# Will this change to a Trainium2 kernel pass its check?

The kernel runs 3 model parts in a row (aimv2, helium, llama1b) on the 8 cores of one Trainium2 chip. It is written with Tile and Bass and kept as a source tree under src/, which a build step joins into one file. The check builds it, runs it in the instruction-level simulator with the race detector on, and compares the outputs with a reference. The source before the change passes.

## The change

~~~diff
--- a/src/common/stream.py
+++ b/src/common/stream.py
@@ -1,15 +1,13 @@
 RING = 12
-WINDOW = 3
+WINDOW = 4
 class Stream:
     def __init__(self, tc):
         self.tc, self.nc = tc, tc.nc
         self.ring = [tc.alloc_semaphore(f"load{i}") for i in range(RING)]
         self.total = [0] * RING
         self.next = 0
-    def trickle(self, name, loads, after=()):
-        self.load(name, loads, after=after, window=WINDOW)
-    def load(self, name, loads, queue="sync", after=(), window=0):
-        done, count, engine = {}, {}, getattr(self.nc, queue)
+    def load(self, name, loads, queue="sync", after=()):
+        done, count, engine, window = {}, {}, getattr(self.nc, queue), WINDOW if after else 0
         with self.tc.tile_critical(name=name, done=done):
             if after:
                 engine.keepalive_nop([engine.lower_ap(t[:]) for t in after])
--- a/src/helium/loads.py
+++ b/src/helium/loads.py
@@ -1,17 +1,17 @@
 from src.common.stream import pieces
 from src.common.types import P
 from src.helium.config import HEADS
-def load_front(k, b, half):
+def load_front(k, b, half, after):
     ins, loads = k.ins, []
     w, first = ((b.wqkv, 0), (b.wtwin, 1024))[half]
     for c, n, name in ((0, HEADS * P, "helium_w_q"), (HEADS * P, P, "helium_w_k"), (HEADS * P + P, P, "helium_w_v")):
         src = ins[name][first : first + 1024, :].rearrange("(k p) c -> p k c", p=P)
-        loads += pieces(w, w[:, :, c : c + n], src, 512 // n)
+        loads += pieces(w, w[:, :, c : c + n], src, 1024 // n)
     if half:
         for raw, name in ((b.cosn, "helium_cos"), (b.sinn, "helium_sin")):
             loads.append((raw, raw[:], ins[name][:, :].rearrange("(t p) c -> p t c", p=P)))
-    k.stream.trickle("load_helium", loads)
-def load_back(k, b):
+    k.stream.load("load_helium", loads, after=after)
+def load_back(k, b, after):
     src = k.ins["helium_w_o"][:, :].rearrange("(k p) c -> p k c", p=P)
-    k.stream.trickle("load_helium_o", pieces(b.wo, b.wo[:], src, 2))
+    k.stream.load("load_helium_o", pieces(b.wo, b.wo[:], src, 4), after=after)
 
--- a/src/llama1b/loads.py
+++ b/src/llama1b/loads.py
@@ -1,20 +1,20 @@
 from src.common.stream import pieces
 from src.common.types import P
 from src.llama1b.config import FIRST, HEAD, HEADS, KT, SEQS
-def load_cache(k, c, which):
+def load_cache(k, c, which, after):
     tensor, name = {"k": (c.kc, "llama1b_k_past"), "v": (c.vc, "llama1b_v_past")}[which]
     src = k.ins[name][:, 0, :, :].rearrange("b (p t) e -> p b t e", p=P)
-    k.stream.trickle("load_cache", pieces(tensor, tensor[:], src, 2))
-def load_front(k, c):
+    k.stream.load("load_cache", pieces(tensor, tensor[:], src, 4), after=after)
+def load_front(k, c, after):
     ins, loads = k.ins, []
     for first, n, name in ((0, HEADS * HEAD, "q"), (HEADS * HEAD, HEAD, "k"), ((HEADS + 1) * HEAD, HEAD, "v")):
         src = ins[f"llama1b_w_{name}"][:, :].rearrange("(k p) c -> p k c", p=P)
         for w, tiles in ((c.wqkv[0], slice(0, FIRST)), (c.wqkv[1], slice(FIRST, KT))):
-            loads += pieces(w, w[:, :, first : first + n], src[:, tiles, :], 512 // n)
+            loads += pieces(w, w[:, :, first : first + n], src[:, tiles, :], 1280 // n)
     for raw, name in ((c.cosn, "cos"), (c.sinn, "sin")):
         loads.append((raw, raw[:], ins[f"llama1b_{name}"][0:1, :].to_broadcast([SEQS, 32])))
-    k.stream.trickle("load_llama1b", loads)
-def load_back(k, c):
+    k.stream.load("load_llama1b", loads, after=after)
+def load_back(k, c, after):
     src = k.ins["llama1b_w_o"][:, :].rearrange("(k p) c -> p k c", p=P)
-    k.stream.trickle("load_llama1b_o", pieces(c.wo, c.wo[:], src, 2))
+    k.stream.load("load_llama1b_o", pieces(c.wo, c.wo[:], src, 4), after=after)
 
--- a/src/llama1b/qkv.py
+++ b/src/llama1b/qkv.py
@@ -10,15 +10,19 @@
         pool.add(g.tensor_scalar(c.sinf[:, i, :], c.sinn[:], sign, None, ALU.mult))
     k.give(pool.add(g.memset(c.spread[:], 0.0)), "llama tables")
     pool.over(c.cosn, c.sinn, c.cosf, c.sinf, c.spread)
-def products(k, c):
+def products(k, c, part):
     nc, bank = k.nc, k.bank[BANK]
-    k.take(k.pe, BANK)
-    k.pe.wait(c.at["gained"])
-    n = k.pe.add(matmul.accumulate(nc, bank[0:SEQS, 0:COLUMNS], [(c.xg[:, i, :], c.w_tile(i)) for i in range(KT)]))
-    k.pe.over(c.xg, *c.wqkv)
-    k.act.wait(n, c.at["rooted"])
-    c.at["raw"] = k.give(k.act.add(nc.scalar.activation(c.raw[:], bank[0:SEQS, 0:COLUMNS], ACT.Copy, scale=c.r[:])), BANK)
-    k.act.over(bank, c.r, c.raw)
+    if part == 0:
+        k.take(k.pe, BANK)
+        k.pe.wait(c.at["gained"])
+    tiles = range(part * KT // 2, (part + 1) * KT // 2)
+    pairs = [(c.xg[:, i, :], c.w_tile(i)) for i in tiles]
+    n = k.pe.add(matmul.accumulate(nc, bank[0:SEQS, 0:COLUMNS], pairs, start=part == 0, stop=part == 1))
+    k.pe.over(c.xg, *c.wqkv, bank)
+    if part:
+        k.act.wait(n, c.at["rooted"])
+        c.at["raw"] = k.give(k.act.add(nc.scalar.activation(c.raw[:], bank[0:SEQS, 0:COLUMNS], ACT.Copy, scale=c.r[:])), BANK)
+        k.act.over(bank, c.r, c.raw)
 def rotate(k, c):
     nc, dve = k.nc, k.dve
     heads = c.raw[:, 0 : N * HEAD].rearrange("b (h s e) -> b h s e", h=N, s=2)
--- a/src/schedule.py
+++ b/src/schedule.py
@@ -55,14 +55,13 @@
         (a_norm.scale, a, 2), (a_qkv.gains, a, dve, range(2)),
         (warm, 7, 3), (a_norm.turn, a, 2), (a_norm.copy, a, 2, act), (a_norm.turn, a, 3), (a_norm.copy, a, 3, dve), (warm, 7, 2),
         (a_loads.load_rest, a),
-        (h_loads.load_front, b, 0),
+        (h_loads.load_front, b, 0, []),
         (a_qkv.gains, a, act, (2, 3)), (a_qkv.gains, a, dve, range(4, 8)),
         (a_qkv.products, a),
         (a_qkv.copies, a),
         CUT,
         (consts.rest,),
         CUT,
-        (h_loads.load_front, b, 1), (h_loads.load_back, b), (l_loads.load_cache, c, "k"), (l_loads.load_cache, c, "v"),
     ]
 def aimv2(k, a, b, c):
     t1, t2, t3, t0 = 1, 2, 3, 0
@@ -79,14 +78,13 @@
         gain(k.dve, a.wg, range(3, 8)), gain(k.act, a.wu, range(2)), (o, a, t3), (o_send, a, t3),
         gain(k.dve, a.wu, range(4, 8)), gain(k.act, a.wu, range(2, 4)),
         CUT, (gains.turn, 7, 2), CUT, (warm, 4, 3),
-        (sq, a, t1, k.dve), (u, a, t1, 0), (sums, a, t1), (roots, a, t1), (o, a, t0), (o_send, a, t0), (u, a, t1, 1), (act, a, t1),
-        (sq, a, t2, k.dve), (u, a, t2, 0), (sums, a, t2), (turn, a, t1), (roots, a, t2), (u, a, t2, 1), (act, a, t2),
-        (down, a, t1), (a_down.send, a, t1), (sq, a, t3, k.dve), (h_weights.add_up, b, (0, 1)),
-        (u, a, t3, 0), (sums, a, t3), (turn, a, t2), (roots, a, t3), (u, a, t3, 1), (act, a, t3), (down, a, t2), (a_down.send, a, t2),
-        (h_weights.add_up, b, (2, 3, 4)), (warm, 2, 4),
-        (a_fold.run, a, t1), (a_fold.send, a, t1), (turn, a, t3), (h_weights.add_up, b, (5, 6)), (down, a, t3), (a_down.send, a, t3),
-        (h_weights.add_up, b, (7,)), (h_weights.angles, b), (warm, 3, 8),
-        (l_loads.load_front, c), (l_loads.load_back, c),
+        (sq, a, t1, k.dve), (h_loads.load_front, b, 1, [a.sq[1]]), (h_loads.load_back, b, [a.sq[1]]),
+        (u, a, t1, 0), (sums, a, t1), (roots, a, t1), (o, a, t0), (o_send, a, t0), (u, a, t1, 1), (act, a, t1),
+        (sq, a, t2, k.dve), (u, a, t2, 0), (sums, a, t2), (roots, a, t2), (warm, 2, 1), (turn, a, t1), (warm, 2, 1),
+        (down, a, t1), (a_down.send, a, t1), (u, a, t2, 1), (act, a, t2), (sq, a, t3, k.act), (h_weights.add_up, b, (0, 1)),
+        (u, a, t3, 0), (sums, a, t3), (roots, a, t3), (turn, a, t2), (down, a, t2), (a_down.send, a, t2), (h_weights.add_up, b, (2, 3)),
+        (a_fold.run, a, t1), (a_fold.send, a, t1), (u, a, t3, 1), (h_weights.add_up, b, (4, 5, 6)), (h_weights.angles, b), (act, a, t3),
+        (h_weights.add_up, b, (7,)), (warm, 2, 4),
     ]
 def helium(k, a, b, c):
     u, act, turn, down, sq, sums, roots = a_up.products, a_up.activate, a_up.turn, a_down.run, a_up.squares, a_up.sums, a_up.roots
@@ -101,16 +99,17 @@
     scores, weights = h_att.scores, h_att.weights
     keys = l_cache.steps(k, c)
     return [
-        *front(0), (sq, a, t0, k.act), (a_fold.run, a, 2), (a_fold.send, a, 2),
-        (sums, a, t0), (roots, a, t0), *rotate(0), (u, a, t0, 0),
-        (scores, b, 0, 0), (scores, b, 0, 1), (a_fold.rows, a, 1), (a_fold.rows, a, 2),
-        (weights, b, 0, 0), (weights, b, 0, 1), (warm, 3, 2), *mix(0),
-        (a_fold.run, a, t3), (a_fold.send, a, t3), (u, a, t0, 1), (act, a, t0), *front(1), (turn, a, t0), (a_fold.rows, a, t3),
+        *front(0)[:1], (l_loads.load_cache, c, "k", [b.sq[0]]), (l_loads.load_front, c, [b.sq[0]]), (l_loads.load_cache, c, "v", [b.sq[0]]),
+        *front(0)[1:], (turn, a, t3), *rotate(0), (down, a, t3), (a_down.send, a, t3),
+        (scores, b, 0, 0), (scores, b, 0, 1), (a_fold.run, a, 2), (a_fold.send, a, 2), (sq, a, t0, k.act),
+        (weights, b, 0, 0), (weights, b, 0, 1), (warm, 2, 1), *mix(0),
+        (sums, a, t0), (roots, a, t0), (u, a, t0, 0), (a_fold.rows, a, 1), (a_fold.rows, a, 2), (u, a, t0, 1), (act, a, t0),
+        *front(1), (a_fold.run, a, t3), (a_fold.send, a, t3), (turn, a, t0), (a_fold.rows, a, t3),
         (warm, 2, 2),
         (h_project.run, b, 0), (l_enter.pick, b, c), (l_enter.send, c),
         *rotate(1), (down, a, t0), (a_down.send, a, t0), (scores, b, 1, 0), (scores, b, 1, 1), *keys[:2],
         (weights, b, 1, 0), (weights, b, 1, 1), *mix(1),
-        (l_enter.gain, c), (l_enter.sums, c), (l_enter.roots, c), *keys[2:], (l_qkv.products, c), (l_outputs.send_early, a, b), (l_outputs.store_early, a, b),
+        (l_enter.gain, c), (l_loads.load_back, c, [c.xg]), (l_qkv.products, c, 0), (l_enter.sums, c), (l_enter.roots, c), (l_qkv.products, c, 1), *keys[2:], (l_outputs.send_early, a, b), (l_outputs.store_early, a, b),
         (l_qkv.tables, c), (h_norm.squares, a, b, 2),
         (l_qkv.rotate, c), *front(2)[1:], (l_scores.spread, c), (h_qkv.swap, b, 2), (h_norm.tables, b, 2),
         (l_scores.scores, c), (h_qkv.values, b, 2), (h_qkv.rotate, b, 2), (h_project.own_columns, a, b, 2),
~~~

## Review

The diff changes load waits, windows, piece sizes and the order of steps, and splits the llama1b products. What does the whole of src/common/stream.py do with the window, the ring of 12 semaphores and the after tiles?

~~~text
$ cat -n src/common/stream.py | sed -n '1,29p'
1	RING = 12
2	WINDOW = 3
3	class Stream:
4	    def __init__(self, tc):
5	        self.tc, self.nc = tc, tc.nc
6	        self.ring = [tc.alloc_semaphore(f"load{i}") for i in range(RING)]
7	        self.total = [0] * RING
8	        self.next = 0
9	    def trickle(self, name, loads, after=()):
10	        self.load(name, loads, after=after, window=WINDOW)
11	    def load(self, name, loads, queue="sync", after=(), window=0):
12	        done, count, engine = {}, {}, getattr(self.nc, queue)
13	        with self.tc.tile_critical(name=name, done=done):
14	            if after:
15	                engine.keepalive_nop([engine.lower_ap(t[:]) for t in after])
16	                done[self.ring[self.next % RING], 16] = [t[:] for t in after]
17	            listed = {(self.next + j) % RING for j in range(len(loads))}
18	            for tensor, dst, src in loads:
19	                i, behind = self.next % RING, (self.next - window) % RING
20	                if window:
21	                    engine.wait_ge(self.ring[behind], count.get(behind, 0 if behind in listed else self.total[behind]))
22	                self.next += 1
23	                count[i] = count.get(i, 0) + 16
24	                self.total[i] += 16
25	                engine.dma_start(dst, src).then_inc(self.ring[i], 16)
26	                done.setdefault((self.ring[i], count[i]), []).append(tensor[:])
27	def pieces(tensor, dst, src, step):
28	    n = dst.shape[1]
29	    return [(tensor, dst[:, i : min(i + step, n)], src[:, i : min(i + step, n)]) for i in range(0, n, step)]
~~~

The stream lines showed a per-load wait on the semaphore window places behind when window is set. The order of steps stands in src/schedule.py. In which order do the first steps stand before the change, and what stands above the lists?

~~~text
$ cat -n src/schedule.py | sed -n '1,80p'
1	from contextlib import ExitStack
2	from src.aimv2 import attention as a_att
3	from src.aimv2 import fold as a_fold
4	from src.aimv2 import loads as a_loads
5	from src.aimv2 import mlp_down as a_down
6	from src.aimv2 import mlp_up as a_up
7	from src.aimv2 import norm as a_norm
8	from src.aimv2 import plan as a_plan
9	from src.aimv2 import project as a_project
10	from src.aimv2 import qkv as a_qkv
11	from src.common import arena, consts, exchange, gains
12	from src.common.core import Core
13	from src.common.play import CUT, play
14	from src.common.warm import warm
15	from src.helium import attention as h_att
16	from src.helium import loads as h_loads
17	from src.helium import norm as h_norm
18	from src.helium import plan as h_plan
19	from src.helium import project as h_project
20	from src.helium import qkv as h_qkv
21	from src.helium import weights as h_weights
22	from src.llama1b import cache as l_cache
23	from src.llama1b import enter as l_enter
24	from src.llama1b import loads as l_loads
25	from src.llama1b import mix as l_mix
26	from src.llama1b import outputs as l_outputs
27	from src.llama1b import plan as l_plan
28	from src.llama1b import project as l_project
29	from src.llama1b import qkv as l_qkv
30	from src.llama1b import scores as l_scores
31	def run(tc, ins, outs):
32	    with ExitStack() as stack:
33	        k = Core(tc, ins, outs, stack)
34	        k.pid = k.nc.gpsimd.partition_id()
35	        a = a_plan.Plan(k.arena)
36	        b = h_plan.Plan(k.arena, a.receive_end)
37	        c = l_plan.Plan(k.arena, b.work_end, b.receive_end)
38	        k.gains = gains.Gains(k.arena, k.consts.end, arena.CONSTS_END)
39	        k.own_slot = (k.nc.vector.partition_id() % 4) * 2
40	        with exchange.opened(tc, a.received + b.received + c.received, 32) as k.exchange, tc.manual_schedule():
41	            play(k, "enter", enter(k, a, b, c))
42	            play(k, "aimv2", aimv2(k, a, b, c))
43	            play(k, "helium", helium(k, a, b, c))
44	def enter(k, a, b, c):
45	    act, dve = k.act, k.dve
46	    return [
47	        (a_loads.load_entry, a),
48	        (consts.first,),
49	        CUT,
50	        (warm, 7, 5), (gains.turn, 7, 1),
51	        CUT,
52	        (a_norm.squares, a, 0, act), (a_norm.squares, a, 1, dve), (a_norm.squares, a, 2, act), (a_norm.squares, a, 3, act),
53	        (a_norm.roots, a, 0, (0,)), (a_norm.scale, a, 0), (a_norm.roots, a, 2, (2, 3)),
54	        (warm, 7, 10), (a_norm.turn, a, 0), (a_norm.copy, a, 0, dve), (warm, 7, 1), (a_norm.turn, a, 1), (a_norm.copy, a, 1, act),
55	        (a_norm.scale, a, 2), (a_qkv.gains, a, dve, range(2)),
56	        (warm, 7, 3), (a_norm.turn, a, 2), (a_norm.copy, a, 2, act), (a_norm.turn, a, 3), (a_norm.copy, a, 3, dve), (warm, 7, 2),
57	        (a_loads.load_rest, a),
58	        (h_loads.load_front, b, 0),
59	        (a_qkv.gains, a, act, (2, 3)), (a_qkv.gains, a, dve, range(4, 8)),
60	        (a_qkv.products, a),
61	        (a_qkv.copies, a),
62	        CUT,
63	        (consts.rest,),
64	        CUT,
65	        (h_loads.load_front, b, 1), (h_loads.load_back, b), (l_loads.load_cache, c, "k"), (l_loads.load_cache, c, "v"),
66	    ]
67	def aimv2(k, a, b, c):
68	    t1, t2, t3, t0 = 1, 2, 3, 0
69	    s, e, w, m, m_send = a_att.scores, a_att.exponents, a_att.weights, a_att.mix, a_att.send
70	    on_dve, on_act = (lambda t: (a_att.copy, a, t, k.dve)), (lambda t: (a_att.copy, a, t, k.act))
71	    o, o_send = a_project.run, a_project.send
72	    gain = lambda lane, w, tiles: (a_up.gains, a, lane, w, tiles)
73	    u, sums, roots, act, turn, down, sq = a_up.products, a_up.sums, a_up.roots, a_up.activate, a_up.turn, a_down.run, a_up.squares
74	    return [
75	        (s, a, t1), (s, a, t2), (s, a, t3), (s, a, t0), (e, a, t1), (e, a, t2), (warm, 4, 2), (w, a, t1), (e, a, t3), (warm, 5, 2),
76	        on_dve(t1), (m, a, t1), (m_send, a, t1), (w, a, t2), (warm, 6, 1), on_act(t2), (e, a, t0), (m, a, t2), (m_send, a, t2),
77	        (w, a, t3), (warm, 5, 2), on_dve(t3), (m, a, t3), (m_send, a, t3), (w, a, t0), (warm, 6, 1), on_act(t0),
78	        (warm, 4, 5), (o, a, t1), (o_send, a, t1), gain(k.dve, a.wg, range(3)), (m, a, t0), (m_send, a, t0), (o, a, t2), (o_send, a, t2),
79	        gain(k.dve, a.wg, range(3, 8)), gain(k.act, a.wu, range(2)), (o, a, t3), (o_send, a, t3),
80	        gain(k.dve, a.wu, range(4, 8)), gain(k.act, a.wu, range(2, 4)),
~~~

The schedule lines showed CUT marks and the play function. How does src/common/play.py turn a list into critical sections, and so where would a load stand in them?

~~~text
$ cat -n src/common/play.py | sed -n '1,21p'
1	CUT = "cut"
2	OUTSIDE = ("send", "store", "load")
3	def play(k, name, steps):
4	    inside, count = [], 0
5	    def flush():
6	        nonlocal count
7	        if inside:
8	            with k.section(f"{name}{count}"):
9	                for fn, *args in inside:
10	                    fn(k, *args)
11	            inside.clear()
12	            count += 1
13	    for step in steps:
14	        if step == CUT:
15	            flush()
16	        elif step[0].__name__.split("__")[-1].startswith(OUTSIDE):
17	            flush()
18	            step[0](k, *step[1:])
19	        else:
20	            inside.append(step)
21	    flush()
~~~

The play lines showed load, send and store steps flush a section. The schedule lines showed Core(tc, ins, outs, stack). How do give and take guard a bank in src/common/core.py?

~~~text
$ cat -n src/common/core.py | sed -n '1,28p'
1	from src.common.arena import Arena
2	from src.common.consts import Consts
3	from src.common.lanes import Lanes
4	from src.common.stream import Stream
5	class Core(Lanes):
6	    def __init__(self, tc, ins, outs, stack):
7	        super().__init__(tc)
8	        self.nc, self.ins, self.outs = tc.nc, ins, outs
9	        self.arena = Arena(tc.nc, stack)
10	        self.bank = self.arena.bank
11	        self.consts = Consts(self.arena, self.touched)
12	        self.stream = Stream(tc)
13	        self.exchange = None
14	        self.held, self.busy = {}, set()
15	    def take(self, lane, *names):
16	        self.wait_for(lane, *names)
17	        for name in names:
18	            if isinstance(name, int):
19	                assert name not in self.busy, f"bank {name} is still in use"
20	                self.busy.add(name)
21	    def wait_for(self, lane, *names):
22	        assert not self.busy & set(names), f"of banks {names} one is still in use"
23	        lane.wait(*(self.held.get(name) for name in names))
24	    def give(self, mark, *names):
25	        for name in names:
26	            self.held[name] = mark
27	            self.busy.discard(name)
28	        return mark
~~~

Give and take hold per-bank marks. The stream lines showed tile_critical with a done map, and waits that take the load's own count on ring semaphores of this load and the running total on the others, so the former look counted from the section's entry. What do the pages in docs/ say about critical sections, their waits and the done map, and on which lines?

~~~text
$ grep -rnE 'critical|done=|keepalive' docs
(library or docs, not printed)
~~~

The grep in docs/ pointed to programming-models/02-tile.md lines 118 to 170 for critical sections and done counts that count from each entry. What do lines 118 to 182 say about ordering, aliases and waits inside the body?

~~~text
$ cat -n docs/trainium-docs/programming-models/02-tile.md | sed -n '116,184p'
(library or docs, not printed)
~~~

The critical section page showed, for sections with done=, that Tile orders accesses at their edges to tensors that alloc_sbuf_tensor_at put on common bytes with distinct names, and that for a semaphore in done= it adds the entry count to the body's own wait_ge and delays the body's increments until the count of the section before is complete. The change reorders the steps that the schedule imports from src/aimv2/mlp_up.py. How do products, sums, roots, activate and turn there take banks?

~~~text
$ cat -n src/aimv2/mlp_up.py | sed -n '1,80p'
1	from src.aimv2.config import EPS, GAIN_M, HID, HIDDEN, KT, STAT, turn_of
2	from src.common import matmul, norms
3	from src.common.arena import wide
4	from src.common.types import ACT, ALU, P
5	GATE, UP, TURN = (4, 6), (5, 7), (0, 1)
6	def gains(k, p, lane, w, tiles):
7	    for i in tiles:
8	        g = k.consts.gains1[:, GAIN_M + i : GAIN_M + i + 1]
9	        if lane is k.act:
10	            n = lane.add(k.nc.scalar.activation(w[:, i, :], w[:, i, :], ACT.Copy, scale=g))
11	        else:
12	            n = lane.add(lane.engine.tensor_scalar(w[:, i, :], w[:, i, :], g, None, ALU.mult))
13	        p.at["gained", id(w), i] = n
14	    lane.over(w)
15	def squares(k, p, t, lane):
16	    x, sq = p.x1R[t], p.sq[t]
17	    if lane is k.act:
18	        inst = k.nc.scalar.activation(sq[:], x[:], ACT.Square)
19	    else:
20	        inst = k.nc.vector.tensor_tensor(sq[:], x[:], x[:], ALU.mult)
21	    p.at["squared", t] = lane.add(inst)
22	    lane.over(x, p.sq[t])
23	def products(k, p, t, part):
24	    nc, i = k.nc, turn_of(t) % 2
25	    gate, up = k.bank[GATE[i]], k.bank[UP[i]]
26	    if part == 0:
27	        k.take(k.pe, GATE[i], UP[i])
28	    for j in range(part * KT // 2, (part + 1) * KT // 2):
29	        one = dict(start=j == 0, stop=j == KT - 1)
30	        k.pe.wait(p.at.get(("gained", id(p.wg), j)), p.at.get(("gained", id(p.wu), j)))
31	        nc.tensor.matmul(gate[:, 0:HIDDEN], p.x1R[t][:, j, :], p.wg[:, j, :], **one)
32	        inst = nc.tensor.matmul(up[:, 0:HIDDEN], p.x1R[t][:, j, :], p.wu[:, j, :], **one)
33	    p.at["multiplied", t] = k.pe.add(inst)
34	    k.pe.over(p.x1R[t], p.wg, p.wu, gate, up)
35	def sums(k, p, t):
36	    number = TURN[turn_of(t) % 2]
37	    bank = k.bank[number]
38	    k.take(k.pe, number)
39	    k.pe.wait(p.at["squared", t])
40	    column = k.consts.stat[:, STAT : STAT + 1]
41	    p.at["summed", t] = k.pe.add(matmul.accumulate(k.nc, bank[:, 0:1], [(p.sq[t][:, j, :], column) for j in range(KT)]))
42	    k.pe.over(p.sq[t], bank)
43	def roots(k, p, t):
44	    nc, number = k.nc, TURN[turn_of(t) % 2]
45	    bank = k.bank[number]
46	    k.dve.wait(p.at["summed", t])
47	    n = k.give(k.dve.add(norms.add_eps(nc.vector, p.mean[t][:], bank[:, 0:1], 4 * EPS)), number)
48	    k.dve.over(bank)
49	    k.pool.wait(n)
50	    n = p.at["rooted", t] = k.pool.add(norms.inverse_root(k, p.rh[t][:], p.mean[t][:]))
51	    k.pool.over(p.mean[t])
52	    k.dve.wait(n)
53	    p.at["halved", t] = k.dve.add(norms.twice_square(nc, p.c[t][:], p.rh[t][:]))
54	    k.dve.over(p.rh[t], p.c[t])
55	def activate(k, p, t):
56	    nc, i = k.nc, turn_of(t) % 2
57	    gate, up = k.bank[GATE[i]], k.bank[UP[i]]
58	    k.take(k.act, ("tanh", i))
59	    k.act.wait(p.at["multiplied", t], p.at["rooted", t])
60	    n = k.act.add(nc.scalar.activation(p.tanh[i][:], gate[:, 0:HIDDEN], ACT.Tanh, scale=p.rh[t][:]))
61	    k.act.over(p.rh[t])
62	    k.take(k.dve, ("gate", i), ("hid", i))
63	    k.dve.wait(n)
64	    n = k.dve.add(nc.vector.scalar_tensor_tensor(p.gate[i][:], p.tanh[i][:], 1.0, gate[:, 0:HIDDEN], ALU.add, ALU.mult))
65	    k.give(n, GATE[i], ("tanh", i))
66	    k.dve.over(gate, p.tanh[i])
67	    k.dve.wait(n, p.at["halved", t])
68	    n = k.dve.add(nc.vector.scalar_tensor_tensor(p.hid[i][:], up[:, 0:HIDDEN], p.c[t][:], p.gate[i][:], ALU.mult, ALU.mult))
69	    p.at["hidden", t] = k.give(n, UP[i], ("gate", i))
70	    k.dve.over(up, p.gate[i], p.c[t], p.hid[i])
71	def turn(k, p, t):
72	    nc, i = k.nc, turn_of(t) % 2
73	    bank = k.bank[TURN[i]]
74	    out = wide(bank)[:, 0 : 3 * P].rearrange("p (j c) -> p j c", j=3)
75	    k.take(k.pe, TURN[i])
76	    k.pe.wait(p.at["hidden", t])
77	    n = k.pe.add(matmul.turn_blocks(nc, out, p.hid[i], k.consts.ident, HID))
78	    k.give(n, ("hid", i))
79	    k.pe.over(p.hid[i])
80	    k.act.wait(n)
~~~

The change also splits the llama1b products and sets new piece sizes for the llama1b loads. Which sizes and bank numbers does src/llama1b give, and where is a bank taken or given?

~~~text
$ grep -rnE 'k\.(take|give|wait_for)\(|bank\[|^[A-Z_, ]+ = ' src/llama1b
src/llama1b/mix.py:4:BANK, MIX = 3, 2
src/llama1b/mix.py:7:    bank, ident = k.bank[BANK], k.consts.ident
src/llama1b/mix.py:8:    k.take(pe, BANK)
src/llama1b/mix.py:18:    c.at["weights turned"] = k.give(dve.add(nc.vector.tensor_copy(c.weightsT[:], past)), BANK)
src/llama1b/mix.py:22:    mix = k.bank[MIX]
src/llama1b/mix.py:23:    k.take(pe, MIX)
src/llama1b/mix.py:34:    c.at["mixed"] = k.give(dve.add(nc.vector.tensor_copy(c.mixT[:], mix[0:HEAD, 0:ROWS])), MIX)
src/llama1b/mix.py:38:    bank = k.bank[BANK]
src/llama1b/mix.py:39:    k.take(pe, BANK)
src/llama1b/mix.py:43:        inst = nc.tensor.matmul(bank[:, 0 : 2 * SEQS], matrix, rhs, start=s == 0, stop=s == 1)
src/llama1b/mix.py:47:    k.give(act.add(nc.scalar.copy(c.mixs[:], bank[:, 0 : 2 * SEQS].rearrange("p (h b) -> p h b", h=2))), BANK)
src/llama1b/config.py:1:SEQS, WIDTH, HEAD, HEADS, PAST = 16, 2048, 64, 4, 512
src/llama1b/config.py:2:KT = 16
src/llama1b/config.py:3:FIRST = 10
src/llama1b/config.py:4:TILES = PAST // 128
src/llama1b/config.py:5:PAIRS = SEQS // 2
src/llama1b/config.py:6:COLUMNS = (HEADS + 2) * HEAD
src/llama1b/config.py:7:ROWS = SEQS * HEADS
src/llama1b/config.py:8:OUT = 256
src/llama1b/config.py:9:EPS = 1e-06
src/llama1b/config.py:10:SCALE = 0.125
src/llama1b/config.py:11:GAIN = 16
src/llama1b/config.py:12:STAT = 2
src/llama1b/project.py:3:BANK = 3
src/llama1b/project.py:5:    nc, out = k.nc, k.bank[BANK][0:SEQS, 0:OUT]
src/llama1b/project.py:6:    k.take(k.pe, BANK)
src/llama1b/project.py:11:    k.give(k.act.add(nc.scalar.copy(c.ys[:], out)), BANK)
src/llama1b/project.py:12:    k.act.over(k.bank[BANK], c.ys)
src/llama1b/plan.py:5:CACHE = {
src/llama1b/plan.py:10:FRONT_A = {"wqkv0": ([P, FIRST, COLUMNS], BF16)}
src/llama1b/plan.py:11:FRONT_B = {"wqkv1": ([P, KT - FIRST, COLUMNS], BF16)}
src/llama1b/plan.py:12:BACK = {"wo": ([P, KT, OUT], BF16)}
src/llama1b/plan.py:13:EARLY = {"cosn": ([SEQS, 32], BF16), "sinn": ([SEQS, 32], BF16), "xs": ([P, 2, SEQS], BF16)}
src/llama1b/plan.py:14:WORK = {
src/llama1b/plan.py:38:RECEIVE = {"xR": ([P, CORES, 2, SEQS], BF16), "mixR": ([P, CORES, 2, SEQS], BF16), "yN": ([SEQS, CORES, OUT], BF16)}
src/llama1b/enter.py:4:BANK = 3
src/llama1b/enter.py:6:    nc, bank = k.nc, k.bank[BANK]
src/llama1b/enter.py:7:    k.take(k.pe, BANK)
src/llama1b/enter.py:10:        inst = nc.tensor.matmul(bank[:, j * SEQS : (j + 1) * SEQS], b.ys[0][:, j * P : (j + 1) * P], k.consts.pick[:], start=True, stop=True)
src/llama1b/enter.py:14:    k.give(k.act.add(nc.scalar.copy(c.xs[:], bank[:, 0 : 2 * SEQS].rearrange("p (j c) -> p j c", j=2))), BANK)
(66 lines in all)
~~~

enter.py uses bank 3. Which banks, lanes and tiles do gain, sums and roots in src/llama1b/enter.py use beside the split products?

~~~text
$ cat -n src/llama1b/enter.py | sed -n '1,37p'
1	from src.common import matmul, norms
2	from src.common.types import ALU, P
3	from src.llama1b.config import EPS, GAIN, KT, SEQS, STAT
4	BANK = 3
5	def pick(k, b, c):
6	    nc, bank = k.nc, k.bank[BANK]
7	    k.take(k.pe, BANK)
8	    k.pe.wait(b.at["projected", 0])
9	    for j in range(2):
10	        inst = nc.tensor.matmul(bank[:, j * SEQS : (j + 1) * SEQS], b.ys[0][:, j * P : (j + 1) * P], k.consts.pick[:], start=True, stop=True)
11	    n = k.pe.add(inst)
12	    k.pe.over(b.ys[0])
13	    k.act.wait(n)
14	    k.give(k.act.add(nc.scalar.copy(c.xs[:], bank[:, 0 : 2 * SEQS].rearrange("p (j c) -> p j c", j=2))), BANK)
15	    k.act.over(bank, c.xs)
16	def send(k, c):
17	    k.exchange.gather(c.xR[:], c.xs[:], "R p j c -> S p R j c")
18	def gain(k, c):
19	    x = c.xR[:].rearrange("p r j c -> p (r j) c")
20	    columns = k.consts.gains2[:, GAIN : GAIN + KT].unsqueeze(2).to_broadcast([P, KT, SEQS])
21	    c.at["gained"] = k.dve.add(k.nc.vector.tensor_tensor(c.xg[:], x, columns, ALU.mult))
22	    k.dve.over(c.xg)
23	    c.at["squared"] = k.dve.add(k.nc.vector.tensor_tensor(c.sq[:], x, x, ALU.mult))
24	    k.dve.over(c.xR, c.sq)
25	def sums(k, c):
26	    bank, column = k.bank[BANK], k.consts.stat[:, STAT : STAT + 1]
27	    k.take(k.pe, BANK)
28	    k.pe.wait(c.at["squared"])
29	    c.at["summed"] = k.pe.add(matmul.accumulate(k.nc, bank[0:SEQS, 0:1], [(c.sq[:, i, :], column) for i in range(KT)]))
30	    k.pe.over(c.sq, bank)
31	def roots(k, c):
32	    k.dve.wait(c.at["summed"])
33	    n = k.give(k.dve.add(norms.add_eps(k.nc.vector, c.mean[:], k.bank[BANK][0:SEQS, 0:1], EPS)), BANK)
34	    k.dve.over(k.bank[BANK])
35	    k.pool.wait(n)
36	    c.at["rooted"] = k.pool.add(norms.inverse_root(k, c.r[:], c.mean[:]))
37	    k.pool.over(c.mean, c.r)
~~~

The llama1b grep listed banks 3 and 2 for mix, enter and project but was cut before qkv. Which bank does src/llama1b/qkv.py hold for products, and which readers follow?

~~~text
$ cat -n src/llama1b/qkv.py | sed -n '1,37p'
1	from src.common import matmul
2	from src.common.types import ACT, ALU
3	from src.llama1b.config import COLUMNS, HEAD, HEADS, KT, SEQS
4	BANK = 2
5	N = HEADS + 1
6	def tables(k, c):
7	    g, pool = k.nc.gpsimd, k.pool
8	    for i, sign in enumerate((-1.0, 1.0)):
9	        pool.add(g.tensor_copy(c.cosf[:, i, :], c.cosn[:]))
10	        pool.add(g.tensor_scalar(c.sinf[:, i, :], c.sinn[:], sign, None, ALU.mult))
11	    k.give(pool.add(g.memset(c.spread[:], 0.0)), "llama tables")
12	    pool.over(c.cosn, c.sinn, c.cosf, c.sinf, c.spread)
13	def products(k, c):
14	    nc, bank = k.nc, k.bank[BANK]
15	    k.take(k.pe, BANK)
16	    k.pe.wait(c.at["gained"])
17	    n = k.pe.add(matmul.accumulate(nc, bank[0:SEQS, 0:COLUMNS], [(c.xg[:, i, :], c.w_tile(i)) for i in range(KT)]))
18	    k.pe.over(c.xg, *c.wqkv)
19	    k.act.wait(n, c.at["rooted"])
20	    c.at["raw"] = k.give(k.act.add(nc.scalar.activation(c.raw[:], bank[0:SEQS, 0:COLUMNS], ACT.Copy, scale=c.r[:])), BANK)
21	    k.act.over(bank, c.r, c.raw)
22	def rotate(k, c):
23	    nc, dve = k.nc, k.dve
24	    heads = c.raw[:, 0 : N * HEAD].rearrange("b (h s e) -> b h s e", h=N, s=2)
25	    cos = c.cosf[:].unsqueeze(1).to_broadcast([SEQS, N, 2, 32])
26	    turnA, turnB = (x[:].rearrange("b h (s e) -> b h s e", s=2) for x in (c.turnA, c.turnB))
27	    dve.wait(c.at["raw"])
28	    k.take(dve, "llama tables")
29	    dve.add(nc.vector.tensor_tensor(turnA, heads, cos, ALU.mult))
30	    for s in range(2):
31	        sin = c.sinf[:, s, :].unsqueeze(1).to_broadcast([SEQS, N, 32])
32	        n = dve.add(nc.vector.tensor_tensor(turnB[:, :, s, :], heads[:, :, 1 - s, :], sin, ALU.mult))
33	    c.at["vnew"] = dve.add(nc.vector.tensor_copy(c.vnew[:], c.raw[:, N * HEAD :]))
34	    dve.over(c.raw, c.cosf, c.sinf, c.vnew)
35	    dve.wait(n)
36	    c.at["rotated"] = dve.add(nc.vector.tensor_tensor(c.turned[:], c.turnA[:], c.turnB[:], ALU.add))
37	    dve.over(c.turnA, c.turnB, c.turned)
~~~

The llama1b lines showed products on bank 2 and sums on bank 3, so the split shares no bank; u of t3 holds banks 4 and 5 across a_fold.run of t1 after the change. How does src/aimv2/fold.py index its banks?

~~~text
$ cat -n src/aimv2/fold.py | sed -n '1,26p'
1	from src.common import matmul
2	from src.common.arena import wide
3	from src.common.types import ALU, CORES, P
4	BANK = (4, 2, 2, 2)
5	def run(k, p, t):
6	    nc, number, bank = k.nc, BANK[t], k.bank[BANK[t]]
7	    out = bank[:, 0:P]
8	    k.take(k.pe, number)
9	    n = k.pe.add(matmul.accumulate(nc, out, [(k.consts.ident[:], p.dnR[t][:, r, :]) for r in range(CORES)]))
10	    k.pe.over(p.dnR[t])
11	    k.dve.wait(n)
12	    p.at["folded", t] = n = k.dve.add(nc.vector.tensor_tensor(p.ys[t][:], out, p.x1f[t][:], ALU.add))
13	    k.give(n, number)
14	    k.dve.over(bank, p.x1f[t], p.ys[t])
15	def send(k, p, t):
16	    k.exchange.gather(p.zR[t - 1][:], p.ys[t][:], "R p c -> S p R c")
17	def rows(k, p, t):
18	    nc, number, bank = k.nc, BANK[t], k.bank[BANK[t]]
19	    out = wide(bank)[:, 0:P]
20	    k.take(k.pe, number)
21	    k.pe.wait(p.at["folded", t])
22	    n = k.pe.add(nc.tensor.transpose(out, p.ys[t][:], k.consts.ident[:]))
23	    k.pe.over(p.ys[t])
24	    k.act.wait(n)
25	    k.give(k.act.add(nc.scalar.copy(p.yn[t][:], out)), number)
26	    k.act.over(bank, p.yn[t])
~~~

Fold indexes by tile number so t1 uses bank 2; whether accumulate accepts start and stop, and warm's wait, stay open. What is accumulate's signature, who passes start or stop, and who calls wait_for?

~~~text
$ grep -rnE 'accumulate\(|wait_for|start=|stop=' src
src/aimv2/project.py:8:    matmul.accumulate(nc, out, [(p.wo[:, i, :], p.mixR[t][:, i, :]) for i in range(KT)], stop=False)
src/aimv2/project.py:9:    n = k.pe.add(nc.tensor.matmul(out, p.xs[:, t, :], k.consts.ident[:], start=False, stop=True))
src/aimv2/fold.py:9:    n = k.pe.add(matmul.accumulate(nc, out, [(k.consts.ident[:], p.dnR[t][:, r, :]) for r in range(CORES)]))
src/aimv2/attention.py:10:    inst = k.nc.tensor.matmul(k.bank[t][:], p.qT[:, t * P : (t + 1) * P], p.kT[:], start=True, stop=True)
src/aimv2/attention.py:45:    n = k.pe.add(matmul.accumulate(nc, bank[:, 0:P], [(p.v[:, j, :], p.PT[t][:, j, :]) for j in range(TILES)]))
src/aimv2/mlp_down.py:14:            inst = matmul.accumulate(nc, bank[:, i * P : (i + 1) * P], pairs)
src/aimv2/mlp_up.py:29:        one = dict(start=j == 0, stop=j == KT - 1)
src/aimv2/mlp_up.py:41:    p.at["summed", t] = k.pe.add(matmul.accumulate(k.nc, bank[:, 0:1], [(p.sq[t][:, j, :], column) for j in range(KT)]))
src/aimv2/qkv.py:20:        one = dict(start=i == 0, stop=i == KT - 1)
src/aimv2/qkv.py:25:                                    start=i == 0 and t == 0, stop=i == KT - 1 and t == TILES - 1)
src/common/warm.py:3:    k.wait_for(k.pe, number, "blank")
src/common/warm.py:5:        inst = nc.tensor.matmul(bank[:], zeros[:, 0:128], zeros[:], start=True, stop=True)
src/common/core.py:16:        self.wait_for(lane, *names)
src/common/core.py:21:    def wait_for(self, lane, *names):
src/common/matmul.py:2:def accumulate(nc, out, pairs, start=True, stop=True):
src/common/matmul.py:6:        inst = nc.tensor.matmul(out, lhsT, rhs, start=start and i == 0, stop=stop and i == len(pairs) - 1)
src/llama1b/mix.py:25:    nc.tensor.matmul(mix[0:HEAD, 0:ROWS], c.vnew[:], c.ownT[:], start=True, stop=False)
src/llama1b/mix.py:30:            inst = nc.tensor.matmul(mix[0:HEAD, cols], c.vc[:, b, t, :], c.weightsT[:, t, cols], start=False, stop=last)
src/llama1b/mix.py:43:        inst = nc.tensor.matmul(bank[:, 0 : 2 * SEQS], matrix, rhs, start=s == 0, stop=s == 1)
src/llama1b/project.py:7:    matmul.accumulate(nc, out, [(c.mixR[:, i // 2, i % 2, :], c.wo[:, i, :]) for i in range(KT)], stop=False)
src/llama1b/project.py:8:    n = k.pe.add(nc.tensor.matmul(out, k.consts.pick[:], b.ys[0][:], start=False, stop=True))
src/llama1b/enter.py:10:        inst = nc.tensor.matmul(bank[:, j * SEQS : (j + 1) * SEQS], b.ys[0][:, j * P : (j + 1) * P], k.consts.pick[:], start=True, stop=True)
src/llama1b/enter.py:29:    c.at["summed"] = k.pe.add(matmul.accumulate(k.nc, bank[0:SEQS, 0:1], [(c.sq[:, i, :], column) for i in range(KT)]))
src/llama1b/scores.py:32:        one = dict(start=j == 0, stop=j == PAIRS - 1)
src/llama1b/scores.py:36:        nc.tensor.matmul(new[0:ROWS, 0:SEQS], c.spread[:, j * ROWS : (j + 1) * ROWS], c.knew[:], start=j == 0, stop=False)
src/llama1b/scores.py:37:    c.at["scored new"] = pe.add(nc.tensor.matmul(new[0:ROWS, 0:SEQS], ident[0:ROWS, 0:ROWS], k.consts.own_key[:], start=False, stop=True))
src/llama1b/qkv.py:17:    n = k.pe.add(matmul.accumulate(nc, bank[0:SEQS, 0:COLUMNS], [(c.xg[:, i, :], c.w_tile(i)) for i in range(KT)]))
src/helium/norm.py:15:    n = k.pe.add(matmul.accumulate(k.nc, bank[:, 0:1], [(b.sq[t % 2][:, j, :], column) for j in range(KT)]))
src/helium/norm.py:37:        inst = nc.tensor.matmul(bank[:, i * P : (i + 1) * P], twice, b.diag[t][:], start=True, stop=True)
src/helium/project.py:13:    matmul.accumulate(nc, out, [(b.mixR[t][:, i // HEADS, i % HEADS, :], b.wo[:, i, :]) for i in range(OUT_KT)], stop=False)
src/helium/project.py:15:        inst = nc.tensor.matmul(out[:, j * P : (j + 1) * P], b.zown[t][:, j, :], k.consts.ident[:], start=False, stop=j == 1)
src/helium/attention.py:13:    nc.tensor.matmul(bank[:, 0:keys], b.qkT[:, h, t * P : keys], b.qkT[:, HEADS, 0:keys], start=True, stop=False)
src/helium/attention.py:14:    n = k.pe.add(nc.tensor.matmul(bank[:, t * P : keys], k.consts.ident[:], k.consts.causal[:], start=False, stop=True))
src/helium/attention.py:44:    n = k.pe.add(matmul.accumulate(nc, bank[:, 0:P], [(b.v[:, j, :], turned[:, j, :]) for j in range(t + 1)]))
src/helium/qkv.py:16:        inst = matmul.accumulate(nc, raw[:, h * P : (h + 1) * P], [(b.wqkv[:, j, h * P : (h + 1) * P], z[:, j, :]) for j in range(KT)])
src/helium/qkv.py:18:        inst = matmul.accumulate(nc, raw[:, N * P :], [(z[:, j, :], b.wqkv[:, j, N * P :]) for j in range(KT)])
src/helium/qkv.py:31:    n = k.pe.add(k.nc.tensor.matmul(k.bank[number][:, 0 : N * P], k.consts.swap[:], b.qkb[t % 2][:], start=True, stop=True))
~~~

Those lines showed accumulate with start and stop, and warm calling wait_for. The end of mlp_up.py after line 80 and most helium bodies stay unread. Does the changed kernel pass the check?

## Verdict

1. The change moves loads later with larger pieces and window 4, reorders steps, and splits llama1b products.
2. Ring: load_llama1b has 10 pieces (2+2 for q, 1+1 for k, 1+1 for v, 2 tables), below RING 12, so no semaphore repeats inside that load. By 02-tile.md, for a semaphore in done= Tile adds the entry count to the body's own wait_ge and holds the body's increments until the count of the section before is complete. load_front half 0 loses its window, but that rule still holds.
3. Bytes: with done=, Tile orders accesses at section edges to tensors that alloc_sbuf_tensor_at put on common bytes with distinct names (02-tile.md), and the new loads still stand in sections of their own.
4. Banks: u of t3 holds 4 and 5 across fold of t1, which uses bank 2 (fold.py 4, 6). Products hold bank 2 while sums and roots use 3. No assertion is met in the bodies read.
5. Split products: accumulate takes start and stop; part 0 starts, part 1 stops, and ACT waits n and rooted in one section.
6. Block: waits point backward in program order; SP's wait for c.xg follows gain.
7. Open: unread helium bodies and mlp_up.py after line 80, weighed as likely safe.

Forecast: passes.

## The check

~~~text
tile_stack_aimv2_helium_llama1b.py: 44 modules, 1505 lines
Relative error of output 0 in the simulator: 4.038e-03
Relative error of output 1 in the simulator: 6.257e-03
Relative error of output 2 in the simulator: 7.532e-03
1 passed
~~~

## What the pass rests on

The check passed, with errors of 4.038e-03, 6.257e-03 and 7.532e-03 on the three outputs. The split products keep bank 2 open across sums and roots, and one ACT wait follows part 1. Does the check fail once that wait no longer names the last matmul?

In products of src/llama1b/qkv.py, part 1 ends with an ACT copy of bank 2 into c.raw that waits for n, the count of the second half of the matmuls, and for rooted. Sums stands between the halves in the PE order, and roots follows it on DVE and Pool, so rooted is reached after sums and says nothing of part 1. Without n, nothing in that section orders the ACT read of bank 2 behind the PE writes of part 1, and the race detector should report the pair.

~~~diff
--- a/src/llama1b/qkv.py
+++ b/src/llama1b/qkv.py
@@ -20,7 +20,7 @@
     n = k.pe.add(matmul.accumulate(nc, bank[0:SEQS, 0:COLUMNS], pairs, start=part == 0, stop=part == 1))
     k.pe.over(c.xg, *c.wqkv, bank)
     if part:
-        k.act.wait(n, c.at["rooted"])
+        k.act.wait(c.at["rooted"])
         c.at["raw"] = k.give(k.act.add(nc.scalar.activation(c.raw[:], bank[0:SEQS, 0:COLUMNS], ACT.Copy, scale=c.r[:])), BANK)
         k.act.over(bank, c.r, c.raw)
 def rotate(k, c):
~~~

Likely a data race: a RaceCondition between the PE matmuls of part 1 writing bank 2 and the ACT activation reading bank 2 into c.raw, in products of src/llama1b/qkv.py.

~~~text
tile_stack_aimv2_helium_llama1b.py: 44 modules, 1505 lines
E   concourse.bass_interp.WorkerRaceCondition: Worker process crashed during simulation: 1 (exit code 1), 2 (exit code 1), 3 (exit code 1), 4 (exit code 1), 6 (exit code 1), 7 (exit code 1)
E   Worker 1 raised bass_rust.PsumBankConflict: PSUM bank conflict (core 0): Activation READ(bank2) and the earlier PE WRITE(bank2) both use PSUM bank 2, partitions 0-31, and nothing orders them: the earlier instruction is PE instruction #617 and engine Activation is only synchronized with PE instructions through #613. Two engines may not access one 2048-byte PSUM bank within the same 32-partition quadrant at the same time, reads included and whether or not their bytes overlap (here partitions 0-15 on PE and 0-15 on Activation): the bank is one single-ported RAM per partition and the hardware does not arbitrate. On trn2 the NEFF runs to completion and NRT reports TRAINIUM_NC_ERROR_TYPE_PSUM_COLLISION (NRT_EXEC_COMPLETED_WITH_ERR, code 1004), a colliding read can return corrupted data and a colliding Activation or DVE write is mostly dropped; measured for every pairing of a PE write, an Activation read or write and a DVE read or write in one block, clean across quadrants and across banks. Order the two with a semaphore wait, or put them on different banks. (neuron-cc's scheduler fence
E   Prior Instruction I-1885 :  PE Matmult out=[dt.float32@bank2_set:[[512, 16], [1, 384]]] in=[dt.bfloat16@timed_kernel/l_wqkv1_292_set+384:[[2304, 128], [1, 384]], dt.bfloat16@timed_kernel/l_xg_300_set+176:[[256, 128], [1, 16]]] start_tensor_calc=False stop_tensor_calc=False tile_size=(128, 32) tile_position=(0, 0)  layer=timed_kernel
E   Current Instruction I-1891 : ACT Activation wait:S[DMAHOSTGEN1_88]>=80 out=[dt.float32@timed_kernel/l_raw_301_set:[[384, 16], [1, 384]]] in=[dt.float32@bank2_set:[[512, 16], [1, 384]], 0, dt.float32@timed_kernel/l_r_315_set:[[1, 16], [1, 1]], 0] func=ActivationFunctionType.Copy  update:S[act]++1 layer=timed_kernel
E   Prior WRITE AP: PhysicalAccessPattern(ap=[[512, 16], [1, 384]], offset=0, dtype=dt.float32, dynamic_ap_info=None, memref='bank2', memsetref='bank2_set', shape_register=None, bass_ap=None)
E   Current READ AP: PhysicalAccessPattern(ap=[[512, 16], [1, 384]], offset=0, dtype=dt.float32, dynamic_ap_info=None, memref='bank2', memsetref='bank2_set', shape_register=None, bass_ap=None)
E   Prior Instruction Traceback:
E     File "test_sim_stack_aimv2_helium_llama1b.py", line 1161, in test_tile_stack_aimv2_helium_llama1b
E       _rtest()
E     File "test_sim_stack_aimv2_helium_llama1b.py", line 867, in test_tile_stack_aimv2_helium_llama1b
E       _ret = tile_stack_aimv2_helium_llama1b_kernel(tc, ins, outs)
E     File "src/main.py:14, in tile_stack_aimv2_helium_llama1b_kernel
E       schedule__run(tc, ins, outs)
E     File "src/schedule.py:43, in schedule__run
E       common_play__play(k, "helium", schedule__helium(k, a, b, c))
E     File "src/common/play.py:17, in common_play__play
E       flush()
E     File "src/common/play.py:10, in flush
E       fn(k, *args)
E     File "src/llama1b/qkv.py:20, in llama1b_qkv__products
E       n = k.pe.add(common_matmul__accumulate(nc, bank[0:llama1b_config__SEQS, 0:llama1b_config__COLUMNS], pairs, start=part == 0, stop=part == 1))
E     File "src/common/matmul.py:6, in common_matmul__accumulate
E       inst = nc.tensor.matmul(out, lhsT, rhs, start=start and i == 0, stop=stop and i == len(pairs) - 1)
E   Current Instruction Traceback:
E     File "test_sim_stack_aimv2_helium_llama1b.py", line 1161, in test_tile_stack_aimv2_helium_llama1b
E       _rtest()
E     File "test_sim_stack_aimv2_helium_llama1b.py", line 867, in test_tile_stack_aimv2_helium_llama1b
E       _ret = tile_stack_aimv2_helium_llama1b_kernel(tc, ins, outs)
E     File "src/main.py:14, in tile_stack_aimv2_helium_llama1b_kernel
E       schedule__run(tc, ins, outs)
E     File "src/schedule.py:43, in schedule__run
E       common_play__play(k, "helium", schedule__helium(k, a, b, c))
E     File "src/common/play.py:17, in common_play__play
E       flush()
E     File "src/common/play.py:10, in flush
E       fn(k, *args)
E     File "src/llama1b/qkv.py:24, in llama1b_qkv__products
E       c.at["raw"] = k.give(k.act.add(nc.scalar.activation(c.raw[:], bank[0:llama1b_config__SEQS, 0:llama1b_config__COLUMNS], common_types__ACT.Copy, scale=c.r[:])), llama1b_qkv__BANK)
E   (The other workers' errors are in this exception's `raised`, and on stderr.)
1 failed
~~~

## Why

In products of src/llama1b/qkv.py the change splits the matmuls into bank 2 around sums and roots, which use bank 3. The ACT copy of bank 2 into c.raw still waits for n, the PE count after part 1, and for rooted. With n alone removed from that wait, the check failed: worker 1 raised PsumBankConflict inside WorkerRaceCondition, ACT being synchronized with PE only through #613 while the earlier matmul #617 wrote the bank. The runs do not isolate the moved loads, their piece sizes, the window of 4 or the other reordered steps.

In these versions of products, the check passed where the ACT copy of bank 2 waited for both n and rooted, and failed where it waited for rooted alone.

Read before the verdict: src/common/stream.py:1-29, src/schedule.py:1-80, src/common/play.py:1-21, src/common/core.py:1-28, docs/trainium-docs/programming-models/02-tile.md:116-184, src/aimv2/mlp_up.py:1-80, src/llama1b/enter.py:1-37, src/llama1b/qkv.py:1-37, src/aimv2/fold.py:1-26.
